# Will this change to a Trainium2 kernel pass its check?

The kernel runs 3 model parts in a row (nomic, lumina, bloom560) on the 8 cores of one Trainium2 chip. It is written with Tile and Bass and kept as a source tree under src/, which a build step joins into one file. The check builds it, runs it in the instruction-level simulator with the race detector on, and compares the outputs with a reference. The source before the change passes.

## The change

~~~diff
--- a/src/common/attention.py
+++ b/src/common/attention.py
@@ -7,11 +7,6 @@
 SCALE = 0.125
 MAXROWS = slice(64, 66)
 LAG, RESUME = 2, 5
-def _merged(one, other):
-    out, n = [], max(len(one), len(other))
-    for i in range(n):
-        out += one[len(one) * i // n:len(one) * (i + 1) // n] + other[len(other) * i // n:len(other) * (i + 1) // n]
-    return out
 def constants(KT, QT, V):
     return [(KT[64:128, :, :], 0.0), (QT[64:128, :, :], 0.0), (V[:, :, :, 64:128], 1.0), (KT[MAXROWS, :, :], -1.0)]
 class Attention:
@@ -28,8 +23,7 @@
         self.scaled = []
         self.probs = Ring(Slot(region.take(f"att_p{i}", [128, unit], BF16)) for i in range(7))
         self.sums = Slot(sums_region.take("att_sums", [64, unit], F32))
-    def bind(self, KT, QT, KA, QA, V, dest, wide, narrow, product, spare):
-        self.spare = spare
+    def bind(self, KT, QT, KA, QA, V, dest, wide, narrow, product):
         self.KT, self.QT, self.KA, self.QA, self.V, self.dest = KT, QT, KA, QA, V, dest
         self.wide, self.narrow, self.product = wide, narrow, product
     def _tiles(self, j):
@@ -77,19 +71,15 @@
             mark = core.on_act(out, in_, "Copy", (done,))
         slot.give(mark)
         self.rows_ready = mark
-    def _plan(self, order, first, second):
+    def _plan(self, order):
         a, b = order
         units = [(2, a), (2, b)] + [(h, j) for j in order for h in range(2)]
         pairs = {j: [partial(self._pair, q, p) for q in self._tiles(j) for p in range(2 * self.parts)] for j in order}
         singles = {j: [partial(self._single, q, p) for q in self._tiles(j) for p in range(self.parts)] for j in order}
-        half = len(pairs[b]) // 2
-        beside = [_merged(singles[b], first), [*second, *pairs[a], self._widen], pairs[b][:half], pairs[b][half:], [], []]
-        return units, singles[a], beside
-    def _widen(self):
-        for ring, slots in self.spare:
-            ring.slots += slots()
-    def begin(self, order, first, second):
-        self.units, maxima, self.beside = self._plan(order, first, second)
+        third, half = len(pairs[a]) // 4, len(pairs[b]) // 2
+        return units, singles[a], [singles[b] + pairs[a][:third], pairs[a][third:], pairs[b][:half], pairs[b][half:], [], []]
+    def begin(self, order):
+        self.units, maxima, self.beside = self._plan(order)
         for f in maxima:
             f()
     def open(self):
--- a/src/lumina/attention.py
+++ b/src/lumina/attention.py
@@ -7,13 +7,11 @@
         after = [exchange.chore(lambda pool, view=view, value=value: pool.memset(view, value), after)]
     return after[0]
 def bound(core):
-    t, banks = core.t, core.banks
+    t = core.t
     att = Attention(core, t["l_att_at"], t["l_att_at"], T, UNIT, T, rows_on_dve=False)
     def dest(h, cols):
         return t["l_mixA"][64 * h:64 * (h + 1), cols] if h < 2 else t["l_mixB"][:, cols]
-    wide, narrow = banks.wide(0), banks.ring(4, 5)
-    att.bind(t["l_KT"], t["l_QT"], t["l_KA"], t["l_QA"], t["l_V"], dest, wide, narrow, banks.slot[7],
-             [(wide, lambda: banks.wide(2).slots), (narrow, lambda: [banks.slot[6]])])
+    att.bind(t["l_KT"], t["l_QT"], t["l_KA"], t["l_QA"], t["l_V"], dest, core.banks.wide(0, 2), core.banks.ring(4, 5, 6), core.banks.slot[7])
     return att
 def send(core, exchange, scaled):
     t = core.t
--- a/src/lumina/plan.py
+++ b/src/lumina/plan.py
@@ -26,7 +26,7 @@
     Region(core, P_WORK, S, (N_FIN, N_FIN)).take("l_xn", [128, D // 2], BF16)
     Region(core, P_MOD, P_WORK, (N_FIN, L_QKV)).take("l_xnT", [128, 8, KX, BLOCK], BF16)
     core.t["l_rope_at"] = Region(core, P_WORK, P_TABLES, (L_QKV, L_QKV))
-    core.t["l_att_at"] = Region(core, P, P_FOLDED, (L_QKV, L_ATT))
+    core.t["l_att_at"] = Region(core, P_WORK, P_WORK + 10400, (L_ATT, L_ATT))
     o = Region(core, P_WORK, P_WORK + 10400, (L_OUT, L_OUT))
     o.take("l_xn2", [128, D], BF16)
     o.take("l_gated", [128, 2, D // 4], F32)
--- a/src/nomic/attention.py
+++ b/src/nomic/attention.py
@@ -8,13 +8,11 @@
         mark = core.on_pool(pool.memset(view, value))
     return mark
 def bound(core):
-    t, banks = core.t, core.banks
+    t = core.t
     att = Attention(core, t["n_att_at"], t["n_sums_at"], OWN, UNIT, T, rows_on_dve=True)
     def dest(h, cols):
         return t["n_mixA"][64 * h:64 * (h + 1), cols] if h < 2 else t["n_mixB"][:, cols]
-    wide = banks.wide(0)
-    att.bind(t["n_KT"], t["n_QT"], t["n_KA"], t["n_QA"], t["n_V"], dest, wide, banks.ring(4, 5, 6), banks.slot[7],
-             [(wide, lambda: banks.wide(2).slots)])
+    att.bind(t["n_KT"], t["n_QT"], t["n_KA"], t["n_QA"], t["n_V"], dest, core.banks.wide(0, 2), core.banks.ring(4, 5, 6), core.banks.slot[7])
     return att
 def send(core, exchange, scaled):
     t = core.t
--- a/src/schedule.py
+++ b/src/schedule.py
@@ -60,27 +60,27 @@
     core.cast()
     core.mark_all(pe, v)
     rope = Rope(core, core.t["n_rope_at"], UNIT, "halves", core.banks.ring(0, 1), core.banks.ring(2, 3))
-    core.stream.need(pe, "w_B", "w_v")
-    tiles = iter(range(10))
-    for c in range(4):
-        rope.run(n_qkv.single_b(core, c))
-        for _ in range(3 if c % 2 else 2):
-            n_qkv.value(core, core.banks.ring(4 + c % 2), next(tiles))
+    core.stream.need(pe, "w_kA", "w_qA", "w_B")
+    jobs = [n_qkv.keys_a(core, c) for c in range(4)] + [n_qkv.queries_a(core, c) for c in range(2)] + [n_qkv.single_b(core, c) for c in range(4)]
+    vring = core.banks.ring(4, 5)
+    for i, job in enumerate(jobs):
+        rope.run(job)
+        if i:
+            n_qkv.value(core, vring, i - 1)
     rope.flush()
+    n_qkv.value(core, vring, 9)
     core.params.turn(core.banks.slot[4])
     core.params.ready.wait(act)
     scond = l_mod.condition(core)
     core.pin_table()
     core.dve.mark().wait(pe)
     padded.wait(pe)
-    core.stream.need(pe, "w_kA", "w_qA")
+    n_in.ffn(core, core.now())
+    l_in.modulation(core)
     att = n_att.bound(core)
-    rope.banks_in, rope.banks_swap = core.banks.ring(2), core.banks.ring(3)
-    pairs = [n_qkv.keys_a(core, c) for c in range(4)] + [n_qkv.queries_a(core, c) for c in range(2)]
-    late = [lambda: (rope.flush(), core.dve.mark().wait(pe)), lambda: (n_in.ffn(core, core.now()), l_in.modulation(core))]
-    att.begin((0, 1), [partial(rope.run, job) for job in pairs[:5]], [partial(rope.run, pairs[5]), *late])
+    att.begin((0, 1))
+    att.open()
     l_ready = l_prep.spread(core)
-    att.open()
     core.act.mark().wait(pe)
     att.run()
     core.banks.unwide(att.wide)
@@ -144,22 +144,19 @@
         m.wait(pe)
     rope = Rope(core, core.t["l_rope_at"], L_UNIT, "pairs", core.banks.ring(0, 1), core.banks.ring(2, 3), core.banks.ring(4, 5))
     vring = core.banks.ring(6, 7)
-    for i, kind in enumerate(("single", "keys", "queries")):
-        rope.run(l_qkv.job(core, kind, 0))
-        for b in range(4)[i:i + 1 + i // 2]:
-            l_qkv.value(core, vring, b)
-    far.wait(pe)
-    rope.run(l_qkv.job(core, "single", 1))
-    for b in range(4, 8):
-        l_qkv.value(core, vring, b)
+    for chunk in range(2):
+        if chunk:
+            far.wait(pe)
+        for i, kind in enumerate(("keys", "queries", "single")):
+            rope.run(l_qkv.job(core, kind, chunk))
+            l_qkv.value(core, vring, 4 * chunk + i)
+        l_qkv.value(core, vring, 4 * chunk + 3)
     rope.flush()
     core.dve.mark().wait(pe)
     core.l_padded.wait(pe)
     far.wait(v)
     att = l_att.bound(core)
-    rope.banks_in, rope.banks_swap, rope.banks_norm = (core.banks.ring(b) for b in (2, 3, 6))
-    late = [partial(rope.run, l_qkv.job(core, kind, 1)) for kind in ("keys", "queries")]
-    att.begin((1, 0), [*late, rope.flush], [lambda: core.dve.mark().wait(pe)])
+    att.begin((1, 0))
     att.open()
     core.act.mark().wait(pe)
     att.run()
~~~

## Review

The diff moves l_att_at in src/lumina/plan.py from a region spanning P to P_FOLDED over L_QKV to L_ATT, to one starting at P_WORK with 10400 bytes over L_ATT. What else does src/lumina/plan.py place near P_WORK, and for which phases?

~~~text
$ cat -n src/lumina/plan.py | sed -n '1,60p'
1	from src.common.arena import Region
2	from src.common.core import BF16, F32
3	from src.common.layout import END, F1, F2, FFN_STATE, KEYS, P, P_FOLDED, P_MOD, P_TABLES, P_WORK, S, W, WO
4	from src.common.norms import Moments
5	from src.common.stages import L_ATT, L_FFN, L_FIN, L_OUT, L_QKV, N_ATT, N_FFN, N_FIN, N_OUT, N_PREP, N_QKV
6	from src.lumina.config import BLOCK, D, EARLY, FT, HEADS, KD, KX, MODS, NEXT, PAIR, T
7	def place(core, low):
8	    w = Region(core, W, W + 9 * 6144, (L_QKV, L_FFN))
9	    for i in range(9):
10	        w.take(f"l_kept{i}" if i < 2 else f"l_unit{i - 2}", [128, 3072], BF16)
11	    w = Region(core, FFN_STATE + 18432, F2, (L_FFN, L_FFN))
12	    for i in range(7, 10):
13	        w.take(f"l_unit{i}", [128, 3072], BF16)
14	    Region(core, WO, F2, (L_QKV, L_OUT)).take("l_wo", [128, KD, D], BF16)
15	    Region(core, P, P_FOLDED, (N_PREP, N_FFN)).take("l_wraw", [128, KD, 3 * 64 * HEADS], BF16)
16	    Region(core, P_FOLDED, P_MOD, (N_FFN, L_QKV)).take("l_wf", [128, KX, 3 * 64 * HEADS], BF16)
17	    Region(core, P_MOD, P_TABLES, (N_PREP, N_OUT)).take("l_wmod", [128, KD, MODS * 128], BF16)
18	    low.take("l_cs", [128, 2, T // 128, 32], BF16)
19	    e = Region(core, P_TABLES, S, (N_PREP, N_ATT))
20	    e.take("l_nat", [128, T // 128, 256], BF16)
21	    Region(core, P_TABLES, S, (N_FFN, L_OUT)).take("l_m2", [128, D], BF16)
22	    e.life = (N_QKV, L_QKV)
23	    e.take("l_tabT", [128, 2, T], BF16)
24	    low.take("l_m5", [128, D], BF16)
25	    Region(core, P_WORK, S, (N_FFN, N_FFN)).take("l_fold", [128, 2, 3 * 64 * HEADS], F32)
26	    Region(core, P_WORK, S, (N_FIN, N_FIN)).take("l_xn", [128, D // 2], BF16)
27	    Region(core, P_MOD, P_WORK, (N_FIN, L_QKV)).take("l_xnT", [128, 8, KX, BLOCK], BF16)
28	    core.t["l_rope_at"] = Region(core, P_WORK, P_TABLES, (L_QKV, L_QKV))
29	    core.t["l_att_at"] = Region(core, P, P_FOLDED, (L_QKV, L_ATT))
30	    o = Region(core, P_WORK, P_WORK + 10400, (L_OUT, L_OUT))
31	    o.take("l_xn2", [128, D], BF16)
32	    o.take("l_gated", [128, 2, D // 4], F32)
33	    Region(core, o.at, S, (L_FIN, L_FIN)).take("l_gated_y", [128, 512], F32)
34	    o.take("l_h2T_own", [128, KD, BLOCK], BF16, (L_OUT, L_FFN))
35	    e = Region(core, P + 16384, P_WORK, (L_OUT, L_FIN))
36	    e.take("l_h2b", [128, KD, NEXT], BF16)
37	    e.take("l_x2b", [128, 8, NEXT], F32)
38	    e.take("l_bparts", [128, 1024], BF16)
39	    e.take("l_x2b_own", [128, 8, NEXT], F32)
40	    e.take("l_h2b_own", [128, KD, NEXT], BF16)
41	    e.life = (L_FFN, L_FIN)
42	    e.take("l_hidb", [128, EARLY, NEXT], BF16)
43	    e.take("l_bpart", [NEXT, 1024], BF16)
44	    e.take("l_silu", [128, 2, PAIR + NEXT], BF16)
45	    core.t["spare"] = e
46	    s = Region(core, S, END, (N_PREP, L_FIN))
47	    s.take("l_scond", [128, KD], BF16)
48	    s.take("l_modc", [128, MODS], F32)
49	    s.take("l_modT", [128, 8, MODS], F32)
50	    s.take("l_plus", [128, 2, KD], F32)
51	    s.take("l_modb", [128, 8 * MODS], BF16)
52	    s.take("l_bias", [128, 2, 3], F32)
53	    s.take("l_vbias", [1, 64 * HEADS], BF16)
54	    s.take("l_ones", [1, 128], BF16)
55	    core.t["l_mo"] = [Moments(s, f"l_mo{i}", 4) for i in range(2)]
56	    core.t["small"] = s
57	    a = Region(core, F2, P, (L_QKV, L_ATT))
58	    a.take("l_KT", [128, HEADS, T], BF16)
59	    a.take("l_QT", [128, HEADS, T], BF16)
60	    a.take("l_V", [128, T // 128, HEADS, 128], BF16)
~~~

src/lumina/plan.py line 28 puts l_rope_at at P_WORK up to P_TABLES for L_QKV, where the moved l_att_at now lies in L_ATT; l_m2 lies from P_TABLES until L_OUT. From the names on lines 26 to 30: what values do P_WORK, P_TABLES and P_FOLDED have, and which other files place tiles there or live over L_ATT?

~~~text
$ grep -rnE 'P_WORK|P_TABLES|P_FOLDED|L_ATT\b|P_MOD\b' src
src/bloom/plan.py:3:from src.common.layout import F1, F2, KEYS, P, P_WORK, S, WO
src/bloom/plan.py:10:    Region(core, P_WORK, P_WORK + 6144, (L_FFN, END)).take("b_wqkv", [128, KD, 384], BF16)
src/bloom/plan.py:11:    a = Region(core, P_WORK + 9216, S, (L_FFN, END))
src/common/stages.py:1:(N_PREP, N_QKV, N_ATT, N_OUT, N_FFN, N_FIN, L_QKV, L_ATT, L_OUT, L_FFN, L_FIN, B_ATT, B_FFN, END) = range(14)
src/common/layout.py:2:P_FOLDED = P + 13824
src/common/layout.py:3:P_MOD = P_FOLDED + 6912
src/common/layout.py:4:P_WORK = P_MOD + 12288
src/common/layout.py:5:P_TABLES = P_MOD + 27648
src/lumina/plan.py:3:from src.common.layout import END, F1, F2, FFN_STATE, KEYS, P, P_FOLDED, P_MOD, P_TABLES, P_WORK, S, W, WO
src/lumina/plan.py:5:from src.common.stages import L_ATT, L_FFN, L_FIN, L_OUT, L_QKV, N_ATT, N_FFN, N_FIN, N_OUT, N_PREP, N_QKV
src/lumina/plan.py:15:    Region(core, P, P_FOLDED, (N_PREP, N_FFN)).take("l_wraw", [128, KD, 3 * 64 * HEADS], BF16)
src/lumina/plan.py:16:    Region(core, P_FOLDED, P_MOD, (N_FFN, L_QKV)).take("l_wf", [128, KX, 3 * 64 * HEADS], BF16)
src/lumina/plan.py:17:    Region(core, P_MOD, P_TABLES, (N_PREP, N_OUT)).take("l_wmod", [128, KD, MODS * 128], BF16)
src/lumina/plan.py:19:    e = Region(core, P_TABLES, S, (N_PREP, N_ATT))
src/lumina/plan.py:21:    Region(core, P_TABLES, S, (N_FFN, L_OUT)).take("l_m2", [128, D], BF16)
src/lumina/plan.py:25:    Region(core, P_WORK, S, (N_FFN, N_FFN)).take("l_fold", [128, 2, 3 * 64 * HEADS], F32)
src/lumina/plan.py:26:    Region(core, P_WORK, S, (N_FIN, N_FIN)).take("l_xn", [128, D // 2], BF16)
src/lumina/plan.py:27:    Region(core, P_MOD, P_WORK, (N_FIN, L_QKV)).take("l_xnT", [128, 8, KX, BLOCK], BF16)
src/lumina/plan.py:28:    core.t["l_rope_at"] = Region(core, P_WORK, P_TABLES, (L_QKV, L_QKV))
src/lumina/plan.py:29:    core.t["l_att_at"] = Region(core, P, P_FOLDED, (L_QKV, L_ATT))
src/lumina/plan.py:30:    o = Region(core, P_WORK, P_WORK + 10400, (L_OUT, L_OUT))
src/lumina/plan.py:35:    e = Region(core, P + 16384, P_WORK, (L_OUT, L_FIN))
src/lumina/plan.py:57:    a = Region(core, F2, P, (L_QKV, L_ATT))
src/lumina/plan.py:61:    a.life = (L_ATT, L_OUT)
src/lumina/plan.py:65:    Region(core, F1 + 6144, WO, (L_QKV, L_ATT)).take("l_QA", [128, T], BF16)
src/lumina/plan.py:66:    Region(core, W + 9 * 6144, KEYS, (L_QKV, L_ATT)).take("l_KA", [128, T], BF16)
~~~

P_TABLES is P_WORK plus 15360 bytes by src/common/layout.py lines 4 and 5, so 10400 bytes stay below l_m2; l_rope_at lies there before and l_xn2 after, and src/bloom/plan.py line 10 puts b_wqkv there from L_FFN. Hazards: rope bytes against probs, probs against l_xn2, psum banks, the moved waits. From the _plan hunk: how does src/common/attention.py allocate and wait?

~~~text
$ cat -n src/common/attention.py | sed -n '1,80p'
1	from functools import partial
2	from concourse import mybir
3	from src.common.banks import BANK
4	from src.common.core import BF16, F32
5	from src.common.mm import accumulate
6	from src.common.sems import Ring, Slot
7	SCALE = 0.125
8	MAXROWS = slice(64, 66)
9	LAG, RESUME = 2, 5
10	def _merged(one, other):
11	    out, n = [], max(len(one), len(other))
12	    for i in range(n):
13	        out += one[len(one) * i // n:len(one) * (i + 1) // n] + other[len(other) * i // n:len(other) * (i + 1) // n]
14	    return out
15	def constants(KT, QT, V):
16	    return [(KT[64:128, :, :], 0.0), (QT[64:128, :, :], 0.0), (V[:, :, :, 64:128], 1.0), (KT[MAXROWS, :, :], -1.0)]
17	class Attention:
18	    def __init__(self, core, region, sums_region, queries, unit, keys, rows_on_dve):
19	        self.core, self.queries, self.unit, self.keys = core, queries, unit, keys
20	        self.tiles, self.per_head = keys // 128, queries // unit
21	        self.width = keys // (2 * -(-keys // (2 * BANK)))
22	        self.parts = keys // (2 * self.width)
23	        self.rows_on_dve = rows_on_dve
24	        qt = queries // 128
25	        self.part = region.take("att_part", [128, qt, 2 * self.parts, 3], F32)
26	        self.top = region.take("att_top", [128, qt, 3], F32)
27	        self.split = region.take("att_split", [128, qt, 2], BF16)
28	        self.scaled = []
29	        self.probs = Ring(Slot(region.take(f"att_p{i}", [128, unit], BF16)) for i in range(7))
30	        self.sums = Slot(sums_region.take("att_sums", [64, unit], F32))
31	    def bind(self, KT, QT, KA, QA, V, dest, wide, narrow, product, spare):
32	        self.spare = spare
33	        self.KT, self.QT, self.KA, self.QA, self.V, self.dest = KT, QT, KA, QA, V, dest
34	        self.wide, self.narrow, self.product = wide, narrow, product
35	    def _tiles(self, j):
36	        return range(-(-j * self.unit // 128), -(-(j + 1) * self.unit // 128))
37	    def _pair(self, q, p):
38	        at = p * self.width
39	        rows = (slice(0, 64), slice(64, 128))
40	        self._maxima([(self.QA[r, 128 * q:128 * (q + 1)], self.KA[r, at:at + self.width]) for r in rows], self.part[:, q, p, 0:2], "X")
41	    def _single(self, q, p):
42	        keys = [slice((2 * p + b) * self.width, (2 * p + b + 1) * self.width) for b in range(2)]
43	        self._maxima([(self.QT[:, 2, 128 * q:128 * (q + 1)], self.KT[:, 2, k]) for k in keys], self.part[:, q, p, 2:3], "XY")
44	    def _maxima(self, operands, out, axes):
45	        core, v = self.core, self.core.nc.vector
46	        slot = self.wide.next()
47	        pair = slot.take(core.nc.tensor)
48	        for b, (lhsT, rhs) in enumerate(operands):
49	            inst = accumulate(core, pair[:, b, 0:self.width], [(lhsT, rhs)])
50	        core.pe.by(inst).wait(v)
51	        slot.give(core.dve.by(v.tensor_reduce(out, pair[:, :, 0:self.width], getattr(mybir.AxisListType, axes), mybir.AluOpType.max)))
52	    def _rows(self, h, j):
53	        core, v, pe = self.core, self.core.nc.vector, self.core.nc.tensor
54	        first, last = self._tiles(j)[0], self._tiles(j)[-1] + 1
55	        parts = self.parts * (2 if h < 2 else 1)
56	        core.dve.mark().wait(v)
57	        top = self.part[:, first:last, 0, h]
58	        if parts > 1:
59	            top = self.top[:, first:last, h]
60	            view = self.part[:, first:last, 0:parts, h]
61	            core.dve.by(v.tensor_reduce(top, view, mybir.AxisListType.X, mybir.AluOpType.max)).wait(v)
62	        core.dve.by(v.tensor_copy(self.split[:, first:last, 0], top)).wait(v)
63	        ready = core.dve.by(v.tensor_sub(self.split[:, first:last, 1], top, self.split[:, first:last, 0]))
64	        slot = self.wide.next()
65	        pair = slot.take(pe)
66	        ready.wait(pe)
67	        for q in range(first, last):
68	            at = 128 * (q - first)
69	            inst = core.nc.tensor.matmul(pair[0:2, 0, at:at + 128], lhsT=self.split[:, q, :], rhs=core.c["ident"],
70	                                         start=True, stop=True)
71	        done = core.pe.by(inst)
72	        out, in_ = self.QT[MAXROWS, h, 128 * first:128 * last], pair[0:2, 0, 0:128 * (last - first)]
73	        if self.rows_on_dve:
74	            done.wait(v)
75	            mark = core.dve.by(v.tensor_copy(out, in_))
76	        else:
77	            mark = core.on_act(out, in_, "Copy", (done,))
78	        slot.give(mark)
79	        self.rows_ready = mark
80	    def _plan(self, order, first, second):
~~~

The grep gave the place of l_att_at and its neighbours. The hunks of the diff in src/schedule.py start at lines 60 and 144. Which statements around the hunk at line 144 order rope, l_value, the wide and narrow rings and the later output stage, on which engines?

~~~text
$ cat -n src/schedule.py | sed -n '125,200p'
125	    yield from pause(16)
126	    yield from b_qkv.gather_x(core, parts_came, next_came[1])
127	    yield from b_qkv.project(core)
128	    b_att.bias(core)
129	    yield from b_att.scores(core)
130	    yield from pause(4)
131	    yield from b_att.mix(core)
132	    came = b_att.share(core, exchange)
133	    yield from pause(10)
134	    came = b_out.project(core, exchange, came)
135	    yield from pause(13)
136	    yield from b_out.ffn(core, came)
137	    yield
138	    came = b_out.parts(core, exchange)
139	    yield from pause(12)
140	    core.y2 = b_out.total(core, came)
141	def lumina(core, exchange, near, far, y_came):
142	    pe, v = core.nc.tensor, core.nc.vector
143	    for m in near:
144	        m.wait(pe)
145	    rope = Rope(core, core.t["l_rope_at"], L_UNIT, "pairs", core.banks.ring(0, 1), core.banks.ring(2, 3), core.banks.ring(4, 5))
146	    vring = core.banks.ring(6, 7)
147	    for i, kind in enumerate(("single", "keys", "queries")):
148	        rope.run(l_qkv.job(core, kind, 0))
149	        for b in range(4)[i:i + 1 + i // 2]:
150	            l_qkv.value(core, vring, b)
151	    far.wait(pe)
152	    rope.run(l_qkv.job(core, "single", 1))
153	    for b in range(4, 8):
154	        l_qkv.value(core, vring, b)
155	    rope.flush()
156	    core.dve.mark().wait(pe)
157	    core.l_padded.wait(pe)
158	    far.wait(v)
159	    att = l_att.bound(core)
160	    rope.banks_in, rope.banks_swap, rope.banks_norm = (core.banks.ring(b) for b in (2, 3, 6))
161	    late = [partial(rope.run, l_qkv.job(core, kind, 1)) for kind in ("keys", "queries")]
162	    att.begin((1, 0), [*late, rope.flush], [lambda: core.dve.mark().wait(pe)])
163	    att.open()
164	    core.act.mark().wait(pe)
165	    att.run()
166	    core.banks.unwide(att.wide)
167	    arrived = l_att.send(core, exchange, att.scaled)
168	    core.warm(core.banks.slot[7], 12)
169	    b_cache.values(core, core.now())
170	    for m in arrived:
171	        m.left.wait(v)
172	    x2 = l_out.project(core, arrived)
173	    marks = l_out.normalize(core, x2)
174	    came, next_came = l_out.share(core, exchange, marks)
175	    ready = l_out.join(core, came, next_came)
176	    b_att.prepare(core)
177	    core.stream.hold(came)
178	    core.l_units.load(3, core.now())
179	    b_att.loads(core)
180	    b_cache.weights(core, [*core.now(), y_came.left])
181	    l_ffn.start(core)
182	    core.warm(core.banks.slot[7], 8)
183	    for m in (ready, *marks):
184	        m.wait(pe)
185	    l_ffn.hidden(core, core.l_units, range(EARLY))
186	    parts_came = l_ffn.early(core, exchange, core.dve.mark())
187	    steps = bloom(core, exchange, parts_came, next_came)
188	    between = lambda: next(steps, None)
189	    hid = l_ffn.hidden(core, core.l_units, range(EARLY, FT), between)
190	    for q in range(len(PIECES)):
191	        bank, came = l_ffn.down(core, exchange, core.l_units, q, hid, between)
192	        l_fin.piece(core, exchange, q, bank, came)
193	    for _ in steps:
194	        pass
195	def finished(core, done):
196	    act, fin = core.nc.scalar, core.count("fin")
197	    for m in (core.pe.mark(), core.dve.mark(), core.pool.mark(), *(c.mark() for name, c in core.counts.items() if name.endswith("_left"))):
198	        m.wait(act)
199	    fin.by(act.activation(core.t["done"][:, :], core.c["eps1e-05"][0:1, :], mybir.ActivationFunctionType.Copy))
200	    stored = {"b_out": core.dve.mark(), **{name: core.counts[name].mark() for name in core.dram}}
~~~

src/schedule.py lines 141 to 166 bind wide and narrow over banks that rope (line 145) and l_value (line 146) used before, and src/common/attention.py line 46 takes pairs from wide. The diff hands in wide(0, 2) and ring(4, 5, 6) at once. From core.banks.wide, how does src/common/banks.py carry the pending reader of each bank into a pair?

~~~text
$ cat -n src/common/banks.py | sed -n '1,50p'
1	from concourse import mybir
2	from src.common.sems import Ring, Slot
3	F32, BF16 = mybir.dt.float32, mybir.dt.bfloat16
4	BANK = 512
5	class Banks:
6	    def __init__(self, nc):
7	        self.all = nc.alloc_psum_tensor("psum_all", [128, 8 * BANK], F32)
8	        self.slot = [Slot(self.all[:, BANK * b:BANK * (b + 1)]) for b in range(8)]
9	    def ring(self, *numbers):
10	        return Ring([self.slot[b] for b in numbers])
11	    def wide(self, *firsts):
12	        ring = Ring([Slot(self.pair(b)) for b in firsts])
13	        for slot, b in zip(ring.slots, firsts):
14	            slot.give(*self.slot[b].owed, *self.slot[b + 1].owed)
15	        return ring
16	    def unwide(self, ring):
17	        for slot, b in zip(ring.slots, (0, 2)):
18	            self.slot[b].give(*slot.owed)
19	            self.slot[b + 1].give(*slot.owed)
20	    def pair(self, b):
21	        return self.all[:, BANK * b:BANK * (b + 2)].rearrange("p (b c) -> p b c", b=2)
22	def half_words(view):
23	    return view.bitcast(BF16)
~~~

src/common/attention.py lines 38 to 51 show that each maxima takes a wide slot; the printed part stops at _plan on line 80. How do open and run use wide, narrow, product, probs, sums and the list beside?

~~~text
$ cat -n src/common/attention.py | sed -n '80,159p'
80	    def _plan(self, order, first, second):
81	        a, b = order
82	        units = [(2, a), (2, b)] + [(h, j) for j in order for h in range(2)]
83	        pairs = {j: [partial(self._pair, q, p) for q in self._tiles(j) for p in range(2 * self.parts)] for j in order}
84	        singles = {j: [partial(self._single, q, p) for q in self._tiles(j) for p in range(self.parts)] for j in order}
85	        half = len(pairs[b]) // 2
86	        beside = [_merged(singles[b], first), [*second, *pairs[a], self._widen], pairs[b][:half], pairs[b][half:], [], []]
87	        return units, singles[a], beside
88	    def _widen(self):
89	        for ring, slots in self.spare:
90	            ring.slots += slots()
91	    def begin(self, order, first, second):
92	        self.units, maxima, self.beside = self._plan(order, first, second)
93	        for f in maxima:
94	            f()
95	    def open(self):
96	        self._rows(*self.units[0])
97	    def run(self):
98	        units = len(self.units)
99	        exps, n = {}, self.tiles
100	        later = {}
101	        for u in range(units):
102	            for kt in range(n):
103	                step = kt + LAG if u == 0 else max(kt + LAG, RESUME + kt // 2)
104	                later.setdefault(u * n + step, []).append((u, kt))
105	        for u in range(units):
106	            self.rows_ready.wait(self.core.nc.tensor)
107	            at = {}
108	            for i, job in enumerate(self.beside[u]):
109	                at.setdefault(i * (n - 3) // len(self.beside[u]), []).append(job)
110	            for kt in range(n):
111	                self._scores(u, kt, exps)
112	                for pu, pkt in later.get(u * n + kt, []):
113	                    self._product(pu, pkt, exps)
114	                if u and kt == 1:
115	                    self._invert(u - 1)
116	                if u and kt == 2:
117	                    self._scale(u - 1)
118	                for f in at.get(kt, []):
119	                    f()
120	                if u + 1 < units and kt == n - 2:
121	                    self._rows(*self.units[u + 1])
122	        for step in range(units * n, units * n + n):
123	            for pu, pkt in later.get(step, []):
124	                self._product(pu, pkt, exps)
125	        self._invert(units - 1)
126	        self._scale(units - 1)
127	        return self.core.dve.mark()
128	    def _scores(self, u, kt, exps):
129	        core = self.core
130	        h, j = self.units[u]
131	        slot = self.narrow.next()
132	        ps = slot.take(core.nc.tensor)[:, 0:self.unit]
133	        done = core.pe.by(accumulate(core, ps, [(self.KT[:, h, 128 * kt:128 * (kt + 1)], self.QT[:, h, self.unit * j:self.unit * (j + 1)])]))
134	        p = self.probs.next()
135	        p.take(core.nc.scalar)
136	        mark = core.on_act(p.view[:, :], ps, "Exp", (done,), scale=SCALE)
137	        slot.give(mark)
138	        exps[u, kt] = (p, mark)
139	    def _product(self, u, kt, exps):
140	        core, h = self.core, self.units[u][0]
141	        p, mark = exps.pop((u, kt))
142	        if kt == 0:
143	            self.product.take(core.nc.tensor)
144	        mark.wait(core.nc.tensor)
145	        ps = self.product.view[:, 0:self.unit]
146	        inst = core.nc.tensor.matmul(ps, lhsT=self.V[:, kt, h, :], rhs=p.view[:, :], start=kt == 0, stop=kt == self.tiles - 1)
147	        done = core.pe.by(inst)
148	        p.give(done)
149	        self.multiplied = done
150	    def _invert(self, u):
151	        core, w = self.core, self.unit
152	        self.sums.take(core.nc.scalar)
153	        ln = core.on_act(self.sums.view[:, :], self.product.view[64:128, 0:w], "Ln", (self.multiplied,))
154	        self.inverse = core.on_act(self.sums.view[:, :], self.sums.view[:, :], "Exp", (ln,), scale=-1.0)
155	    def _scale(self, u):
156	        core, w, v = self.core, self.unit, self.core.nc.vector
157	        h, j = self.units[u]
158	        self.inverse.wait(v)
159	        mark = core.dve.by(v.tensor_mul(self.dest(h, slice(w * j, w * (j + 1))), self.product.view[0:64, 0:w], self.sums.view[:, :]))
~~~

src/common/attention.py lines 29 to 30 build probs and sums as Ring and Slot objects, imported from src/common/sems.py. Where does src define the classes Region, Slot, Ring and Rope, and where mark, take and give?

~~~text
$ grep -rnE 'class (Region|Slot|Ring|Rope|Banks|Mark|Count)|def (take|give|next|wide|unwide|ring|mark|flush|mark_all|pin_table|on_act|on_pool|need|hold)\b|n_att_at|l_att_at|n_sums_at|l_rope_at|n_rope_at' src
src/schedule.py:62:    rope = Rope(core, core.t["n_rope_at"], UNIT, "halves", core.banks.ring(0, 1), core.banks.ring(2, 3))
src/schedule.py:145:    rope = Rope(core, core.t["l_rope_at"], L_UNIT, "pairs", core.banks.ring(0, 1), core.banks.ring(2, 3), core.banks.ring(4, 5))
src/common/arena.py:18:class Region:
src/common/arena.py:21:    def take(self, name, shape, dtype, life=None):
src/common/core.py:27:    def mark_all(self, *engs):
src/common/core.py:36:    def pin_table(self):
src/common/core.py:38:    def on_pool(self, inst):
src/common/core.py:40:    def on_act(self, out, in_, func="Copy", after=(), **kw):
src/common/banks.py:5:class Banks:
src/common/banks.py:9:    def ring(self, *numbers):
src/common/banks.py:11:    def wide(self, *firsts):
src/common/banks.py:16:    def unwide(self, ring):
src/common/stream.py:15:    def hold(self, *marks):
src/common/stream.py:18:    def need(self, eng, *names):
src/common/rope.py:11:class Rope:
src/common/rope.py:23:    def flush(self):
src/common/sems.py:1:class Mark:
src/common/sems.py:6:class Count:
src/common/sems.py:13:    def mark(self):
src/common/sems.py:20:class Slot:
src/common/sems.py:23:    def take(self, *engs):
src/common/sems.py:28:    def give(self, *marks):
src/common/sems.py:30:class Ring:
src/common/sems.py:33:    def next(self):
src/nomic/plan.py:15:    core.t["n_att_at"] = s
src/nomic/plan.py:35:    core.t["n_rope_at"] = Region(core, e.at, e.at + 4608, (N_QKV, N_QKV))
src/nomic/plan.py:43:    core.t["n_sums_at"] = Region(core, k.at, P, (N_QKV, N_ATT))
src/nomic/attention.py:12:    att = Attention(core, t["n_att_at"], t["n_sums_at"], OWN, UNIT, T, rows_on_dve=True)
src/lumina/plan.py:28:    core.t["l_rope_at"] = Region(core, P_WORK, P_TABLES, (L_QKV, L_QKV))
src/lumina/plan.py:29:    core.t["l_att_at"] = Region(core, P, P_FOLDED, (L_QKV, L_ATT))
src/lumina/attention.py:11:    att = Attention(core, t["l_att_at"], t["l_att_at"], T, UNIT, T, rows_on_dve=False)
~~~

src/common/banks.py lines 11 to 15 hand the owed marks of both banks to each pair. src/common/attention.py lines 129 to 159 show probs and sums, and the grep named the classes without bodies. In src/nomic/plan.py the sums lie apart. The hunk at line 60 drops w_v from need: where is w_v loaded and awaited?

~~~text
$ grep -rnE '"w_v"|"w_B"|"w_kA"|"w_qA"|stream\.(need|hold|load|add|first)|def (need|spread|prepare|loads|modulation)\(' src
src/bloom/attention.py:7:def prepare(core):
src/bloom/attention.py:13:def loads(core):
src/bloom/attention.py:18:    core.stream.load("b_alibi", t["b_alibi"][:, :], table[:, :].to_broadcast([32, PAST]), after)
src/bloom/attention.py:21:        core.stream.load("b_slope", t["b_slope"][B * h:B * (h + 1), 0:1], src, after)
src/bloom/attention.py:24:    core.stream.need(v, "b_alibi", "b_slope")
src/bloom/attention.py:73:    core.stream.need(pe, "b_V")
src/bloom/cache.py:10:            core.stream.load("b_K", core.t["b_K"][:, first:first + 8, h, :], _keys(core.ins["bloom560_k_past"], first, 8, h), after)
src/bloom/cache.py:13:    core.stream.need(pe, "b_K")
src/bloom/cache.py:26:            core.stream.load("b_V", core.t["b_V"][:, first:first + 8, h, :], _keys(core.ins["bloom560_v_past"], first, 8, h), after)
src/bloom/cache.py:28:    ins, t, load = core.ins, core.t, core.stream.load
src/bloom/qkv.py:26:    core.stream.need(pe, "b_wqkv")
src/bloom/out.py:8:    core.stream.need(pe, "b_wo")
src/bloom/out.py:23:    core.stream.need(pe, "b_wu")
src/bloom/out.py:36:    core.stream.need(pe, "b_wd")
src/bloom/out.py:49:    core.stream.need(pe, "b_bias")
src/schedule.py:63:    core.stream.need(pe, "w_B", "w_v")
src/schedule.py:76:    core.stream.need(pe, "w_kA", "w_qA")
src/schedule.py:116:    core.stream.hold(far)
src/schedule.py:177:    core.stream.hold(came)
src/common/params.py:13:        self.core.stream.load("params", self.rows[self.n:self.n + k, :], vec.rearrange("(k p) -> k p", p=128))
src/common/params.py:18:            self.core.stream.load("params", self.rows[self.n:self.n + 1, 64 * i:64 * (i + 1)], vec.unsqueeze(0))
src/common/params.py:23:        core.stream.need(pe, "params")
src/common/stream.py:18:    def need(self, eng, *names):
src/common/consts.py:39:    core.stream.need(v, "ident_f32")
src/common/consts.py:46:    core.cast = lambda: (core.stream.need(v, "const"), core.dve.by(v.tensor_copy(tile[:, :], staged[:, :])))
src/nomic/inputs.py:5:    t, load, pid = core.t, core.stream.load, core.pid
src/nomic/inputs.py:13:            _projections(core, pid, ("w_kA", "w_qA"))
src/nomic/inputs.py:14:    _projections(core, pid, ("w_B", "w_v"))
src/nomic/inputs.py:28:    for name, at, source, first, n in (("w_kA", 0, "k", pair, 128), ("w_qA", 128, "q", pair, 128), ("w_B", 256, "q", single, 64),
src/nomic/inputs.py:29:                                       ("w_B", 320, "k", single, 64), ("w_v", 384, "v", pair, 128), ("w_v", 512, "v", single, 64)):
src/nomic/inputs.py:31:            core.stream.load(name, w[:, :, at:at + n], views[source][:, :, bass.ds(first, n)])
src/nomic/inputs.py:33:    ins, t, load, block = core.ins, core.t, core.stream.load, (core.pid & 1) * 4 + ((core.pid >> 1) & 3)
src/nomic/inputs.py:44:        core.stream.load(f"n_w{name[0]}", out[:, n * i:n * (i + 1), :], view[:, n * i:n * (i + 1), :], after)
src/nomic/ffn.py:9:    core.stream.need(pe, "n_wg", "n_wu")
src/nomic/ffn.py:34:    core.stream.need(core.nc.tensor, "n_wd")
src/nomic/out_proj.py:9:    core.stream.need(pe, "n_wo", "n_x_own")
src/nomic/out_proj.py:56:    core.stream.need(v, "n_rows")
src/nomic/qkv.py:21:    core.stream.need(pe, "w_v")
src/nomic/prep.py:18:    core.stream.need(v, "tables")
src/nomic/prep.py:26:        core.stream.need(pe, f"x{tile - tile % 5 % 2 if tile % 5 < 4 else tile}")
(55 lines in all)
~~~

src/nomic/qkv.py line 21 awaits w_v on PE itself and src/nomic/inputs.py loads it in its own place, so the dropped name is covered if that line is in value. src/bloom/attention.py defines prepare at line 7 and loads at line 13, run at src/schedule.py lines 176 and 179. Which engine or queue writes there, and after which marks?

~~~text
$ cat -n src/bloom/attention.py | sed -n '1,30p'
1	import numpy as np
2	from concourse import mybir
3	from src.common.banks import half_words
4	from src.common.mm import accumulate, transposes
5	from src.bloom.config import B, PAST, SCALE
6	TOP, SUM, INV, NEW, SLOPE = range(5)
7	def prepare(core):
8	    t, v = core.t, core.nc.vector
9	    core.dve.by(v.memset(t["b_Q"][:, :, :], 0.0))
10	    core.dve.by(v.memset(t["b_qk"][:, :], 0.0))
11	    core.dve.by(v.memset(t["b_one"][:, :], 1.0))
12	    core.dve.by(v.memset(t["b_ones"][:, :], 1.0))
13	def loads(core):
14	    t = core.t
15	    key = 4 * np.arange(128)[None, :] + np.arange(4)[:, None]
16	    table = core.nc.inline_tensor((PAST - key).reshape(1, PAST).astype(np.float32))
17	    after = core.now()
18	    core.stream.load("b_alibi", t["b_alibi"][:, :], table[:, :].to_broadcast([32, PAST]), after)
19	    for h in range(2):
20	        src = core.ins["bloom560_slope"][h:h + 1].unsqueeze(0).to_broadcast([B, 1])
21	        core.stream.load("b_slope", t["b_slope"][B * h:B * (h + 1), 0:1], src, after)
22	def bias(core):
23	    t, v = core.t, core.nc.vector
24	    core.stream.need(v, "b_alibi", "b_slope")
25	    stat = t["b_stat"]
26	    core.dve.by(v.tensor_scalar_mul(stat[:, SLOPE:SLOPE + 1], t["b_slope"][:, 0:1], -1.0)).wait(v)
27	    core.dve.by(v.tensor_scalar_mul(t["b_alibi"][:, :], t["b_alibi"][:, :], stat[:, SLOPE:SLOPE + 1]))
28	def scores(core):
29	    t, v, pe = core.t, core.nc.vector, core.nc.tensor
30	    core.dve.mark().wait(v)
~~~

prepare in src/bloom/attention.py lines 8 to 12 issues DVE memsets, and loads starts its transfers after core.now() on line 17. src/bloom/plan.py lines 10 and 11, printed by the P_WORK grep, put b_wqkv at P_WORK and a region at P_WORK plus 9216. Which bloom tiles lie there, and what other place and life have b_V and b_K?

~~~text
$ cat -n src/bloom/plan.py | sed -n '1,45p'
1	from src.common.arena import Region
2	from src.common.core import BF16, F32
3	from src.common.layout import F1, F2, KEYS, P, P_WORK, S, WO
4	from src.common.stages import B_ATT, B_FFN, END, L_FFN, L_OUT, L_QKV, N_FIN, N_PREP
5	from src.bloom.config import B, D, FT, KD, PAST
6	def place(core):
7	    Region(core, KEYS, F1, (L_QKV, B_ATT)).take("b_KT", [128, B, PAST], BF16)
8	    Region(core, P, P + 16384, (L_OUT, B_ATT)).take("b_V", [128, B, 2, 256], BF16)
9	    Region(core, WO, F2, (N_FIN, N_FIN)).take("b_K", [128, B, 2, 256], BF16)
10	    Region(core, P_WORK, P_WORK + 6144, (L_FFN, END)).take("b_wqkv", [128, KD, 384], BF16)
11	    a = Region(core, P_WORK + 9216, S, (L_FFN, END))
12	    a.take("b_wu", [128, KD, 128 * FT], BF16)
13	    a.take("b_scores", [32, PAST + 4], F32)
14	    a.take("b_alibi", [32, PAST], F32)
15	    a.take("b_P", [32, PAST + 4], BF16)
16	    Region(core, F1, WO, (L_FFN, END)).take("b_wd", [128, FT, D], BF16)
17	    c = Region(core, F2 + 6144 + 3072 + 6528, P, (L_FFN, END))
18	    c.take("b_wo", [128, KD, 128], BF16)
19	    c.take("b_parts", [128, D], BF16)
20	    s = core.t["spare"]
21	    s.life = (L_FFN, END)
22	    r = core.t["small"]
23	    r.life = (N_PREP, END)
24	    r.take("b_mixes", [128, KD, B], BF16)
25	    r.take("b_ys", [128, KD, B], F32)
26	    s.take("b_xT", [128, KD, B], BF16)
27	    s.take("b_x", [128, KD, B], F32)
28	    s.take("b_c", [128, KD, B], F32)
29	    s.take("b_sq", [128, KD, B], F32)
30	    s.take("b_h", [128, KD, B], BF16)
31	    s.take("b_mom", [128, 3, B], F32)
32	    s.take("b_qkv", [128, 3, B], F32)
33	    s.take("b_Q", [128, B, 32], BF16)
34	    s.take("b_qk", [128, 32], F32)
35	    s.take("b_one", [128, 1], F32)
36	    s.take("b_slope", [32, 1], BF16)
37	    s.take("b_stat", [32, 8], F32)
38	    s.take("b_diag", [32, 2, B], F32)
39	    s.take("b_PT", [128, 4, 32], BF16)
40	    s.take("b_mix", [128, B], BF16)
41	    s.take("b_mid", [128, 2, B], F32)
42	    s.take("b_y", [128, B], F32)
43	    s.take("b_pre", [128, FT, B], F32)
44	    s.take("b_hid", [128, FT, B], BF16)
45	    s.take("b_bias", [1, D], BF16)
~~~

src/bloom/plan.py shows b_V at P and b_wqkv, b_wu behind P_WORK from L_FFN, loaded later than the output stage by src/schedule.py line 180. Open: rope tiles at l_rope_at now share bytes with att tiles directly after rope.flush, and banks pass from rope to pairs. Which engines write and read rope tiles and give back banks in src/common/rope.py?

~~~text
$ cat -n src/common/rope.py | sed -n '1,80p'
1	from src.common.core import BF16, F32
2	from src.common.mm import accumulate
3	from src.common.sems import Ring, Slot
4	class Job:
5	    def __init__(self, pairs, cos, sin, stack, dests, norm=None, shape=None):
6	        self.pairs, self.cos, self.sin, self.stack, self.dests, self.norm = pairs, cos, sin, stack, dests, norm
7	        self.shape = shape or (lambda view: view)
8	class Norm:
9	    def __init__(self, bias, gain, gained, eps):
10	        self.bias, self.gain, self.gained, self.eps = bias, gain, gained, eps
11	class Rope:
12	    def __init__(self, core, region, width, swap, banks_in, banks_swap, banks_norm=None):
13	        self.core, self.width, self.swap = core, width, core.c[swap]
14	        self.raw = Ring(Slot(region.take(f"rope_raw{i}", [128, width], BF16)) for i in range(3))
15	        self.part = Ring(Slot(region.take(f"rope_part{i}", [128, 2, width], BF16)) for i in range(2))
16	        self.banks_in, self.banks_swap, self.banks_norm = banks_in, banks_swap, banks_norm
17	        if banks_norm:
18	            self.square = Ring(Slot(region.take(f"rope_sq{i}", [128, width], BF16)) for i in range(2))
19	            self.inv = Ring(Slot((region.take(f"rope_ln{i}", [128, width], F32), region.take(f"rope_inv{i}", [128, width], BF16))) for i in range(2))
20	        self.pending = None
21	    def run(self, job):
22	        self._project(job)
23	    def flush(self):
24	        if self.pending:
25	            self._turn(*self.pending)
26	            self.pending = None
27	        return self.core.dve.mark()
28	    def _project(self, job):
29	        core, n = self.core, self.width
30	        bank = self.banks_in.next()
31	        ps = bank.take(core.nc.tensor)[:, 0:n]
32	        done = core.pe.by(accumulate(core, job.shape(ps), job.pairs))
33	        raw = self.raw.next()
34	        raw.take(core.nc.scalar)
35	        if job.norm:
36	            copied = core.on_act(raw.view[:, :], ps, "Identity", (done,), scale=job.norm.gain, bias=job.norm.gained)
37	            sq = self.square.next()
38	            sq.take(core.nc.scalar)
39	            squared = core.on_act(sq.view[:, :], ps, "Square", bias=job.norm.bias)
40	            bank.give(squared)
41	        else:
42	            sq = squared = None
43	            copied = core.on_act(raw.view[:, :], ps, "Copy", (done,))
44	            bank.give(copied)
45	        if self.pending:
46	            self._turn(*self.pending)
47	        self.pending = (job, raw, copied, sq, squared)
48	    def _scale(self, job, sq, squared):
49	        core, n = self.core, self.width
50	        bank = self.banks_norm.next()
51	        ps = bank.take(core.nc.tensor)[:, 0:n]
52	        squared.wait(core.nc.tensor)
53	        summed = core.pe.by(accumulate(core, ps, [(core.c["heads"], sq.view[:, :])]))
54	        sq.give(summed)
55	        slot = self.inv.next()
56	        ln, inv = slot.take(core.nc.scalar)
57	        mark = core.on_act(ln[:, :], ps, "Ln", (summed,), scale=1.0 / 64, bias=core.c[f"eps{job.norm.eps}"])
58	        bank.give(mark)
59	        return slot, inv, core.on_act(inv[:, :], ln[:, :], "Exp", (mark,), scale=-0.5)
60	    def _turn(self, job, raw, copied, sq, squared):
61	        core, n, v = self.core, self.width, self.core.nc.vector
62	        bank = self.banks_swap.next()
63	        ps = bank.take(core.nc.tensor)[:, 0:n]
64	        copied.wait(core.nc.tensor)
65	        swapped = core.pe.by(accumulate(core, ps, [(self.swap, raw.view[:, :])]))
66	        if job.norm:
67	            slot, inv, inverted = self._scale(job, sq, squared)
68	        part = self.part.next()
69	        part.take(v)
70	        copied.wait(v)
71	        core.dve.by(v.tensor_mul(part.view[:, 0, :], raw.view[:, :], job.cos))
72	        swapped.wait(v)
73	        both = core.dve.by(v.tensor_mul(part.view[:, 1, :], ps, job.sin))
74	        bank.give(both)
75	        raw.give(both)
76	        both.wait(v)
77	        whole = part.view[:, 0, :] if job.stack is None else job.stack
78	        if job.norm:
79	            core.dve.by(v.tensor_add(part.view[:, 0, :], part.view[:, 0, :], part.view[:, 1, :])).wait(v)
80	            inverted.wait(v)
~~~

src/common/rope.py shows PE, ACT and DVE on rope tiles, with marks given before core.dve.mark().wait(pe). l_prep.spread stays open, which the hunk at src/schedule.py line 60 moves behind att.open, while wide(0, 2) now holds banks 0 to 3 from binding on. Which banks do spread and modulation use in src/lumina?

~~~text
$ grep -rnE 'banks|def (spread|modulation|condition|value)\(|core\.now\(|pool\.|transposes\(' src/lumina
src/lumina/handover.py:1:from src.common.banks import half_words
src/lumina/handover.py:17:    done = core.pe.by(transposes(core, [(ps[:, k, :], t["l_xn"][:, 128 * k:128 * (k + 1)]) for k in range(KX)]))
src/lumina/inputs.py:16:def modulation(core):
src/lumina/mod.py:3:def condition(core):
src/lumina/mod.py:9:    ps = core.banks.slot[6].take(pe)
src/lumina/mod.py:16:    mark = core.dve.by(v.tensor_add(t["l_modc"][:, :], core.banks.slot[6].view[:, 0:MODS], core.params.col("l_b_mod", 0, MODS)))
src/lumina/mod.py:17:    core.banks.slot[6].give(mark)
src/lumina/fold.py:32:    bank = core.banks.slot[6]
src/lumina/fold.py:51:            bank = core.banks.slot[4 + (3 * n + q) % 2]
src/lumina/attention.py:7:        after = [exchange.chore(lambda pool, view=view, value=value: pool.memset(view, value), after)]
src/lumina/attention.py:10:    t, banks = core.t, core.banks
src/lumina/attention.py:14:    wide, narrow = banks.wide(0), banks.ring(4, 5)
src/lumina/attention.py:15:    att.bind(t["l_KT"], t["l_QT"], t["l_KA"], t["l_QA"], t["l_V"], dest, wide, narrow, banks.slot[7],
src/lumina/attention.py:16:             [(wide, lambda: banks.wide(2).slots), (narrow, lambda: [banks.slot[6]])])
src/lumina/ffn.py:34:    core.glu_banks = core.banks.ring(4, 5, 6, 7)
src/lumina/ffn.py:37:    core.l_down, core.side = core.banks.ring(0, 1), core.banks.ring(2, 3)
src/lumina/out_proj.py:1:from src.common.banks import half_words
src/lumina/out_proj.py:14:        bank = core.banks.slot[q]
src/lumina/out_proj.py:37:    banks = core.banks.slot[4], core.banks.slot[5]
src/lumina/out_proj.py:38:    ps = [half_words(b.take(pe))[:, 0:KD // 2 * BLOCK].rearrange("p (k c) -> p k c", c=BLOCK) for b in banks]
src/lumina/out_proj.py:43:        turned = core.pe.by(transposes(core, [(ps[k % 2][:, k // 2, :], t["l_xn2"][:, 128 * k:128 * (k + 1)]) for k in ks]))
src/lumina/out_proj.py:52:    banks[0].give(d)
src/lumina/out_proj.py:53:    banks[1].give(a)
src/lumina/out_proj.py:61:    bank = core.banks.slot[4]
src/lumina/qkv.py:21:def value(core, ring, b):
src/lumina/prep.py:1:from src.common.banks import half_words
src/lumina/prep.py:4:def spread(core):
src/lumina/prep.py:20:        done = core.pe.by(transposes(core, moves))
~~~

The grep did not show whether spread takes a bank: src/lumina/prep.py has the half_words import, def spread at line 4 and the transposes at line 20 among the matches. modulation shows no bank either. That hazard stays open; old code already had banks 0 and 1 in a pair before spread, which does not close it for 2 and 3. The question now is whether the changed kernel passes.

## Verdict

1. The change finishes every rope job before att.begin, gives the maxima both wide pairs at once, moves l_prep.spread behind att.open, and moves l_att_at to P_WORK.
2. Rope bytes: l_rope_at (src/lumina/plan.py line 28) now shares bytes with the attention tiles. Before, they lay apart. Now src/schedule.py lines 155 and 156 flush and make PE wait for DVE; rope.py lines 53 to 75 show PE, ACT and DVE accesses chained, and att_part (DVE) and probs (ACT) are written after PE marks (attention.py lines 50 and 136). Lines of rope.py past 80 were not read.
3. Later tiles: l_xn2 and l_gated follow in L_OUT. attention.py lines 148 to 159 put ACT behind the last product and DVE behind ACT. b_wqkv and b_wu belong to L_FFN, with weights called at line 180 with core.now(). The writers in out_proj.py were only partly seen, so this is likely closed.
4. Banks: banks.py lines 11 to 19 carry owed marks into pairs and back for 0 and 2.
5. Dropped w_v: src/nomic/qkv.py line 21 makes PE wait for it, likely inside value.
6. Maxima: the beside jobs of a unit are issued before its loop issues the rows of the next unit (lines 108 to 121).
7. Weighs most, open: whether spread, issued after the pairs exist, takes a bank at all. It likely takes none of banks 0 to 3. The outcome is likely a pass.

Forecast: passes.

## The check

~~~text
tile_stack_nomic_lumina_bloom560.py: 47 modules, 2150 lines
Relative error of output 0 in the simulator: 4.426e-03
Relative error of output 1 in the simulator: 5.024e-03
Relative error of output 2 in the simulator: 6.356e-03
1 passed
~~~

## What the pass rests on

The kernel passed, so the moved spread did no harm. The strongest candidate is the PE wait for DVE behind rope.flush at src/schedule.py lines 155 and 156 in the earlier numbering, because att.begin reads rope's results at once, as it did before the change. Which engine writes the destinations at the end of a turn in src/common/rope.py, past line 80?

~~~text
$ cat -n src/common/rope.py | sed -n '76,110p'
76	        both.wait(v)
77	        whole = part.view[:, 0, :] if job.stack is None else job.stack
78	        if job.norm:
79	            core.dve.by(v.tensor_add(part.view[:, 0, :], part.view[:, 0, :], part.view[:, 1, :])).wait(v)
80	            inverted.wait(v)
81	            mark = core.dve.by(v.tensor_mul(whole, part.view[:, 0, :], inv[:, :]))
82	            slot.give(mark)
83	        else:
84	            mark = core.dve.by(v.tensor_add(whole, part.view[:, 0, :], part.view[:, 1, :]))
85	        mark.wait(v)
86	        for first, rows, dest in job.dests:
87	            mark = core.dve.by(v.tensor_copy(dest, whole[first:first + rows, :]))
88	        part.give(mark)
~~~

The destinations are written by DVE copies on lines 86 and 87 of src/common/rope.py, and the sums before them by DVE adds, so a PE read that no wait puts behind them is unordered. The read check or the race detector will likely meet this. Where in lib/concourse are their messages raised?

~~~text
$ grep -rnE 'potentially conflicting|uninitialized|RaceCondition' lib/concourse
(library or docs, not printed)
~~~

The grep pointed to lib/concourse/race_detector.pyi lines 41 to 54 and 141 for the race classes, and to flags for the read check in bass_interp_rust.pyi; no line showed which message comes first. From the class lines of race_detector.pyi: when does the detector judge an access?

~~~text
$ cat -n lib/concourse/race_detector.pyi | sed -n '40,119p'
(library or docs, not printed)
~~~

The lines read in race_detector.pyi showed the error classes, but not when an SBUF access is judged. The wait between rope.flush and core.l_padded in src/schedule.py is the one to take away. Does the kernel then fail, and with the read check or with the race detector?

The change runs every lumina rope job before att.begin; as in the source before it, the singles that att.begin runs read QT and KT soon after the flush. DVE copies those results at src/common/rope.py lines 86 and 87, after ACT has made the inverse. core.dve.mark().wait(pe) is what holds PE until these copies are done; the first pair of banks owes marks of ACT. Without it PE likely reads QT and KT before the last single job is written, which is a read of unwritten or stale bytes, and otherwise a data race between PE and DVE.

~~~diff
--- a/src/schedule.py
+++ b/src/schedule.py
@@ -152,7 +152,6 @@
             l_qkv.value(core, vring, 4 * chunk + i)
         l_qkv.value(core, vring, 4 * chunk + 3)
     rope.flush()
-    core.dve.mark().wait(pe)
     core.l_padded.wait(pe)
     far.wait(v)
     att = l_att.bound(core)
~~~

Bad read: a PE matmul in the lumina maxima likely finds bytes of l_QT or l_KT that DVE has not yet written, and the check stops on uninitialized or conflicting bytes before a race is named.

~~~text
tile_stack_nomic_lumina_bloom560.py: 47 modules, 2149 lines
E   concourse.bass_interp.WorkerFailure: Worker process crashed during simulation: 1 (exit code 1), 2 (exit code 1), 3 (exit code 1), 4 (exit code 1), 5 (exit code 1), 6 (exit code 1), 7 (exit code 1), 8 (exit code 1)
E   Worker 1 raised RuntimeError: Attempt to read data for sbuf tensor timed_kernel/l_QT_188 (id: 100) accessed memory that's potentially conflicting with
E     - timed_kernel/n_QT_125 (debug: Some(OpDebugInfo(OpDebugInfoData { op_name: None, tensorizer_id: None, filename: Some("tile_stack_nomic_lumina_bloom560.py"), lineno: Some(75), bass_funcname: Some("common_arena__Arena.place"), kernel_name: Some("test_tile_stack_nomic_lumina_bloom560:timed_kernel"), 
E     - timed_kernel/n_part_rest_136 (debug: Some(OpDebugInfo(OpDebugInfoData { op_name: None, tensorizer_id: None, filename: Some("tile_stack_nomic_lumina_bloom560.py"), lineno: Some(75), bass_funcname: Some("common_arena__Arena.place"), kernel_name: Some("test_tile_stack_nomic_lumina_bloom560:timed_kernel"), 
E    [len(self.mem_ids) = 196]
E   caused by RuntimeError: in instruction I-2766: OpDebugInfo(OpDebugInfoData { op_name: None, tensorizer_id: None, filename: Some("tile_stack_nomic_lumina_bloom560.py"), lineno: Some(321), bass_funcname: Some("common_mm__accumulate"), kernel_name: Some("test_tile_stack_nomic_lumina_bloom560:timed_kernel"), 
E   (The other workers' errors are in this exception's `raised`, and on stderr.)
1 failed
~~~

## Why

In src/schedule.py, lumina flushes rope before att.begin, and core.dve.mark().wait(pe) then holds PE until the DVE copies at src/common/rope.py lines 86 and 87 are done. The source before the change has this wait too, and the diff keeps it. With it, the changed kernel passed; with it alone taken away, worker 1 stopped in accumulate on a read of l_QT whose bytes potentially conflicted with n_QT and n_part_rest. That is the read check, not the race detector, and the printed message does not name the caller of accumulate. The runs do not isolate the move of l_att_at, the wide pairs, the reordered rope jobs or the later l_prep.spread.

Carry away: in these sources, lumina's first attention maxima follow a rope flush and a PE wait for DVE; with that wait the changed kernel passed, and without it a read of l_QT failed.

Read before the verdict: src/lumina/plan.py:1-60, src/common/attention.py:1-80, src/schedule.py:125-200, src/common/banks.py:1-50, src/common/attention.py:80-159, src/bloom/attention.py:1-30, src/bloom/plan.py:1-45, src/common/rope.py:1-80.
